# Will this change to a Trainium2 kernel pass its check?

The kernel runs 3 model parts in a row (tinyllama, hgrn, minicpm2) on the 8 cores of one Trainium2 chip. It is written with Tile and Bass and kept as a source tree under src/, which a build step joins into one file. The check builds it, runs it in the instruction-level simulator with the race detector on, and compares the outputs with a reference. The source before the change passes.

## The change

~~~diff
--- a/src/common/exchange.py
+++ b/src/common/exchange.py
@@ -39,9 +39,12 @@
             self.opening.__exit__(None, None, None)
             self._open_next()
     def _settle(self, loose=LOOSE):
-        for key in list(self.unread)[: max(len(self.unread) - loose, 0)]:
-            cc, slot, count, sources = self.unread.pop(key)
-            cc.wait_inc(slot, count, acquire_for_writing=sources, block_collective=True)
+        self.free_sources(*list(self.unread)[: max(len(self.unread) - loose, 0)])
+    def free_sources(self, *names):
+        for name in names:
+            if name in self.unread:
+                cc, slot, count, sources = self.unread.pop(name)
+                cc.wait_inc(slot, count, acquire_for_writing=sources, block_collective=True)
     def finish(self):
         self._settle(0)
     def hold(self, instruction):
--- a/src/hgrn/mlp.py
+++ b/src/hgrn/mlp.py
@@ -3,22 +3,21 @@
 from src.hgrn.config import D, KT, OWNERS
 def row(cx, whole, on_pool=True):
     return norm.gathered_row(cx, cx["sums_allxg2" + whole.name][:OWNERS], D, "row4", (7,), whole.name, on_pool)
-def up(cx, part, ring, early=0):
+def up(cx, part, ring, scale=()):
     x, n = cx["xg2_all" + part.name], part.n
     hid = cx.tile("hid2", [128, 4, n], BF16, part.name)
     ktiles = [(k, x[:, k // 2, (k % 2) * n : (k % 2) * n + n]) for k in range(KT)]
-    waiting = []
     for i in (0, 2):
         ps = cx.bank([128, 2, 2, n], F32, ring)
         for j in range(2):
             for side in range(2):
                 at = side * 512 + (i + j) * 128
                 last = matmul.accumulate(cx, [(ps[:, j, side], lambda k, at=at: cx.stream.ktile("wgu2", k)[:, at : at + 128])], ktiles)
-        waiting.append((i, ps))
-        if i >= 2 * early:
-            for j, ps in waiting:
-                glu.gated(cx, ps[:], cx["row4" + part.name][:], hid[:, j : j + 2, :])
-            waiting = []
+            if j == 0:
+                yield last
+        for _ in scale:
+            pass
+        glu.gated(cx, ps[:], cx["row4" + part.name][:], hid[:, i : i + 2, :])
         yield last
 def down(cx, part, ring):
     hid, n = cx["hid2" + part.name], part.n
--- a/src/minicpm2/plan.py
+++ b/src/minicpm2/plan.py
@@ -26,7 +26,7 @@
 def _down(ins, t):
     return [(t[:], ins["minicpm2_w_down"].rearrange("(k p) n -> p k n", p=120))]
 LOADS = [
-    Load("k_past", "downB", "proj2", _past("minicpm2_k_past")),
+    Load("k_past", "downA", "proj2", _past("minicpm2_k_past")),
     Load("wq3", "tail", "qkv3", by_ktiles(KT, 320, 4, lambda ins: [(at, ins["minicpm2_w_" + x]) for at, x in ((0, "q"), (192, "k"), (256, "v"))])),
     Load("v_past", "tail", "mix", _past("minicpm2_v_past")),
     Load("wp3", "tail", "proj3", rows_192("minicpm2_w_o_own")),
--- a/src/schedule.py
+++ b/src/schedule.py
@@ -14,10 +14,10 @@
 GROUPS = (
     ("mixA", "mixB", "xg1A", "xg1 sums A", "mixC", "xg1B", "xg1 sums B", "xg1C", "xg1 sums C"),
     (
-        "part1A", "y0gA", "y0g sums A", "part1B", "part1C", "y0gB", "y0g sums B", "zA", "y0gC", "y0g sums C", "xg2A",
-        "xg2 sums A", "zB", "zT", "xg2T", "xg2 sums T", "xg2B", "xg2 sums B", "zD", "part2T", "part2A", "x3",
+        "part1A", "y0gA", "y0g sums A", "part1B", "part1C", "y0gB", "y0g sums B", "zA", "y0gC", "y0g sums C", "zB",
+        "xg2A", "zT", "xg2 sums A", "xg2T", "xg2 sums T", "xg2B", "xg2 sums B", "zD", "part2T", "part2A", "x3",
     ),
-    ("xg2D", "xg2 sums D", "m", "y0", "x4", "part2B", "part2D", "y1AB", "y2", "y1C"),
+    ("y0", "xg2D", "xg2 sums D", "m", "part2B", "x4", "part2D", "y1AB", "y2", "y1C"),
 )
 UP, DOWN = (6, 0, 1, 2), (3, 4, 5)
 ORDERED = {getattr(mybir.EngineType, e) for e in ("PE", "Activation", "DVE", "Pool", "SP")}
@@ -35,7 +35,7 @@
         with tc.manual_schedule(engines=ORDERED):
             start(cx)
             tinyllama(cx)
-            minicpm2(cx, hgrn(cx))
+            minicpm2(cx, *hgrn(cx))
             cx.exchange.finish()
 def start(cx):
     consts.warm(cx)
@@ -78,15 +78,16 @@
     some(up, 1)
     some(c, 3)
     some(up, 1)
-    go(c, up, mlp1.down(cx, A, DOWN))
+    go(c, up)
+    cx.stream.feed("k_past")
+    go(mlp1.down(cx, A, DOWN))
     some(scale, 1)
     up, summed = mlp1.up(cx, C, UP, scale), finish1.reduce(cx, A, 3)
     some(up, 2)
     cx.stream.hold(some(up, 1))
     go(summed)
 def hgrn(cx):
-    cx.stream.depth = 2
-    cx.stream.feed("k_past", "wgu2", "wd2")
+    cx.stream.feed("wgu2", "wd2")
     p2.join_ends(cx)
     go(mlp1.down(cx, B, DOWN), mlp1.down(cx, C, DOWN))
     gated, summed, turning = gates.run(cx, A, (6, 0, 1, 2, 4)), finish1.reduce(cx, B, 5), cache.turn(cx, (3, 5))
@@ -95,39 +96,40 @@
     go(gated, summed)
     some(turning, 2)
     go(scan.run(cx, A, [A]), finish1.reduce(cx, C, 3))
-    some(turning, 5)
-    a = project2.run(cx, A, A, 3)
+    some(turning, 6)
+    go(gates.run(cx, B, (6, 0, 1, 2, 4)), scan.run(cx, B, [B]))
+    a, up, sent = project2.run(cx, A, A, 3), mlp2.up(cx, A, (4, 2), mlp2.row(cx, A)), scan.run(cx, C, [TAIL, BODY])
     some(a, 2)
-    go(gates.run(cx, B, (6, 0, 1, 2, 4)), a, scan.run(cx, B, [B]), gates.run(cx, C, (5, 6, 0, 1, 2)))
-    up, sent = mlp2.up(cx, A, (4, 2), early=1), scan.run(cx, C, [TAIL, BODY])
+    go(gates.run(cx, C, (5, 6, 0, 1, 2)))
+    some(sent, 1)
+    qkv3.prepare(cx)
+    go(a, turning)
     some(up, 1)
-    some(sent, 1)
-    scale = mlp2.row(cx, A)
-    some(scale, 1)
-    qkv3.prepare(cx)
-    go(turning, scale, project2.run(cx, TAIL, C, 6), project2.run(cx, B, B, 5), up, sent)
+    go(project2.run(cx, TAIL, C, 6), project2.run(cx, B, B, 5), sent, up)
     few, down, scale = mlp2.few(cx, TAIL, (0, 1)), mlp2.down(cx, A, (2, 3, 4)), mlp2.row(cx, B)
     some(few, 1)
+    cx.stream.depth = 2
     cx.stream.feed("wq3", "v_past", "wp3")
     go(few, down)
     some(scale, 1)
-    go(finish2.reduce(cx, TAIL, TAIL, 5), scale)
-    up = mlp2.up(cx, B, (0, 1))
+    up, stored = mlp2.up(cx, B, (4, 5), scale), finish1.store(cx, 3)
     some(up, 1)
-    return up
-def minicpm2(cx, b):
+    go(finish2.reduce(cx, TAIL, TAIL, 6))
+    some(up, 2)
+    some(stored, 1)
+    return up, stored
+def minicpm2(cx, b, stored):
     asking, scored, mixed = qkv3.run(cx), scores.run(cx), mix.run(cx)
     some(asking, 1)
     cx.stream.feed("wgu3")
     go(project2.run(cx, BODY, C, 6), asking)
     some(scored, 1)
     cx.stream.feed("wd3")
-    go(b, scored, mixed)
-    scale, d, stored = mlp2.row(cx, BODY), mlp2.up(cx, BODY, (4, 5)), finish1.store(cx, 3)
+    go(b, scored, mixed, mlp2.down(cx, B, (4, 5, 6)), stored)
+    scale = mlp2.row(cx, BODY)
     some(scale, 1)
-    go(finish2.reduce(cx, A, A, 1), scale, d)
-    some(stored, 1)
-    go(project3.run(cx), mlp2.down(cx, B, (4, 5, 6)), mlp2.down(cx, BODY, (4, 5, 6)), stored)
+    go(finish2.reduce(cx, A, A, 1), mlp2.up(cx, BODY, (2, 3), scale))
+    go(project3.run(cx), mlp2.down(cx, BODY, (4, 5, 6)))
     raised = mlp3.up(cx)
     some(raised, 12)
     go(finish2.reduce(cx, B, B, 2))
--- a/src/tinyllama/mlp.py
+++ b/src/tinyllama/mlp.py
@@ -1,4 +1,5 @@
 from src.common import glu, matmul, norm, pipeline
+from src.common.chunks import C
 from src.common.ctx import ALU, BF16, F32
 from src.tinyllama.config import D, KT
 from src.tinyllama.plan import join_end
@@ -47,6 +48,8 @@
         yield last
 def down(cx, chunk, ring):
     hid, n = cx["hid1" + chunk.name], chunk.n
+    if chunk is C:
+        cx.exchange.free_sources("part1A")
     part = cx.tile("part1", [128, 8, 2, n], BF16)
     def weights(s, m, k):
         at = s * 256 + m * 128
--- a/src/tinyllama/plan.py
+++ b/src/tinyllama/plan.py
@@ -7,11 +7,11 @@
     ("gain32", 64, "in", "attn"), ("wide", 1536, "in", "attn"), ("table", 1536, "in", "attn"), ("wkv", 4096, "in", "attn"),
     ("raw", 768, "in", "attn", 2), ("both", 1536, "in", "attn", 2), ("turned", 2304, "in", "attn"), ("v", 1152, "in", "attn"),
     ("p", 1536, "in", "attn", 4), ("pT", 1536, "in", "attn", 4),
-    ("mixT", 512, "in", "upB", 3), ("mix_all", 4096, "in", "upB", 3),
+    ("mixT", 512, "in", "downB", 3), ("mix_allA", 4096, "in", "proj"), ("mix_allB", 4096, "in", "proj"), ("mix_allC", 4096, "in", "upB"),
     ("xn1", 1024, "proj", "gatesA", 3), ("xg1", 512, "proj", "gatesA", 3),
     ("xg1_allA", 4096, "in", "upA"), ("xg1_allB", 4096, "in", "upB"), ("xg1_allC", 4096, "in", "upC"),
     ("row2", 512, "upA", "upC", 3), ("hid1A", 1536, "upA", "downA"), ("hid1B", 1536, "upB", "downB"), ("hid1C", 1536, "upC", "downB"),
-    ("part1", 4096, "downA", "gatesB", 3), ("recv1A", 4096, "upA", "upC"), ("recv1B", 4096, "upA", "gatesA"), ("recv1C", 4096, "upA", "gatesA"),
+    ("part1", 4096, "downA", "gatesB", 2), ("recv1A", 4096, "upA", "upC"), ("recv1B", 4096, "upA", "gatesA"), ("recv1C", 4096, "upA", "gatesA"),
     ("y0", 512, "upC", "proj3", 3), ("y0g", 512, "upC", "tail", 3),
     ("y0g_allA", 4096, "upA", "gatesA"), ("y0g_allB", 4096, "upA", "gatesB"), ("y0g_allC", 4096, "upA", "gatesB"),
 ]
~~~

## Review

The change alters exchange settling, SBUF lifetimes, part1 buffer count and the order of steps. How does src/schedule.py order the steps and collective groups before the change?

~~~text
$ cat -n src/schedule.py | sed -n '1,80p'
1	from concourse import bass, mybir
2	from src.common import arena, consts, matmul, vectors
3	from src.common.chunks import A, ALL, B, BODY, C, TAIL
4	from src.common.ctx import BF16, F32, Ctx
5	from src.common.exchange import Exchange
6	from src.common.stream import Stream
7	from src.common.weave import run as go, some
8	from src.tinyllama import plan as p1, inputs, qkv as qkv1, attention, project as project1, mlp as mlp1, finish as finish1
9	from src.hgrn import plan as p2, gates, scan, project as project2, mlp as mlp2, finish as finish2
10	from src.minicpm2 import plan as p3, cache, qkv as qkv3, scores, mix, project as project3, mlp as mlp3, finish as finish3
11	LOADS = vectors.LOADS + p1.LOADS + p2.LOADS + p3.LOADS
12	BUFFERS = consts.BUFFERS + p1.BUFFERS + p2.BUFFERS + p3.BUFFERS + [b for load in LOADS for b in load.buffers()]
13	EXCHANGES = p1.EXCHANGES | p2.EXCHANGES | p3.EXCHANGES
14	GROUPS = (
15	    ("mixA", "mixB", "xg1A", "xg1 sums A", "mixC", "xg1B", "xg1 sums B", "xg1C", "xg1 sums C"),
16	    (
17	        "part1A", "y0gA", "y0g sums A", "part1B", "part1C", "y0gB", "y0g sums B", "zA", "y0gC", "y0g sums C", "xg2A",
18	        "xg2 sums A", "zB", "zT", "xg2T", "xg2 sums T", "xg2B", "xg2 sums B", "zD", "part2T", "part2A", "x3",
19	    ),
20	    ("xg2D", "xg2 sums D", "m", "y0", "x4", "part2B", "part2D", "y1AB", "y2", "y1C"),
21	)
22	UP, DOWN = (6, 0, 1, 2), (3, 4, 5)
23	ORDERED = {getattr(mybir.EngineType, e) for e in ("PE", "Activation", "DVE", "Pool", "SP")}
24	def run(tc, ins, outs):
25	    places = arena.solve(BUFFERS)
26	    with tc.tile_pool(name="arena", bufs=1) as sbuf, tc.psum_pool(name="banks", bufs=1) as psum:
27	        cx = Ctx(tc, dict(ins), outs, sbuf, psum, places)
28	        owned = bass.ds((cx.pid % 6) * 256, 256)
29	        for name in ("hgrn_w_o", "minicpm2_w_o"):
30	            cx.ins[name + "_own"] = cx.ins[name][:, owned]
31	        for name in vectors.OWNED:
32	            cx.ins[name + "_own"] = cx.ins[name][owned]
33	        cx.ins["tinyllama_x_own"] = cx.ins["tinyllama_x"][:, bass.ds(cx.pid * 256, 256)]
34	        cx.stream = Stream(cx, LOADS)
35	        with tc.manual_schedule(engines=ORDERED):
36	            start(cx)
37	            tinyllama(cx)
38	            minicpm2(cx, hgrn(cx))
39	            cx.exchange.finish()
40	def start(cx):
41	    consts.warm(cx)
42	    consts.identity(cx, "ident", BF16)
43	    consts.identity(cx, "ident32", F32)
44	    inputs.load(cx)
45	    cx.stream.feed("vec_rows", "wo1")
46	    cx.stream.feed("wgu1", count=4)
47	    cx.stream.feed("x_own", "own_rows", "bias_o")
48	    cx.stream.feed("wgu1", count=3)
49	    cx.stream.depth = 3
50	    cx.exchange = Exchange(cx, [[(name, EXCHANGES[name]) for name in group] for group in GROUPS])
51	def tinyllama(cx):
52	    consts.build(cx)
53	    qkv1.prepare(cx)
54	    matmul.keep_warm(cx, 7168, 4)
55	    woven = attention.run(cx)
56	    some(woven, 1)
57	    vectors.turn(cx)
58	    gates.prepare(cx)
59	    a, b, c = (project1.run(cx, chunk, n) for n, chunk in enumerate(ALL))
60	    cx.stream.hold(some(a, 1))
61	    cx.stream.feed("wgu1", count=2)
62	    go(a, woven)
63	    some(b, 3)
64	    up, scale = mlp1.up_by_rows(cx, A, (3, 4, 5)), mlp1.row(cx, A)
65	    cx.stream.hold(some(up, 1))
66	    cx.stream.feed("wgu1", "wd1", "wg2", "wp2")
67	    go(b)
68	    some(up, 6)
69	    some(scale, 1)
70	    some(up, 3)
71	    go(scale)
72	    scale = mlp1.row(cx, B)
73	    some(up, 2)
74	    some(scale, 1)
75	    some(up, 2)
76	    go(scale, up)
77	    up, scale = mlp1.up(cx, B, UP), mlp1.row(cx, C)
78	    some(up, 1)
79	    some(c, 3)
80	    some(up, 1)
~~~

How does src/common/exchange.py open groups, count arrivals and wait for the sources to be read?

~~~text
$ cat -n src/common/exchange.py | sed -n '1,80p'
1	from concourse import mybir
2	from concourse.replica_groups import get_cc_xor_peer_info
3	from src.common.ctx import F32
4	GROUPS = [list(range(8))]
5	ARMS = 256
6	FROM_ALL = "recv3"
7	DRAM = "dram"
8	SLOTS = 64
9	LOOSE = 6
10	ROWS = "R p f -> S p R f"
11	class Exchange:
12	    def __init__(self, cx, groups):
13	        self.cx, self.groups, self.at, self.todo, self.unread = cx, groups, -1, [], {}
14	        self._open_next()
15	    def _open_next(self):
16	        self.at += 1
17	        if self.at == len(self.groups):
18	            return
19	        cx, group = self.cx, self.groups[self.at]
20	        self.todo = [name for name, _ in group]
21	        self._settle()
22	        landing = [self._landing(*tile) for _, tiles in group for tile in tiles]
23	        slots = SLOTS if self.at == 0 else 2 * len(group)
24	        self.opening = cx.tc.collective(replica_groups=GROUPS, shared_outs=landing, sems=slots, stream=f"group{self.at % 2}")
25	        self.cc = self.opening.__enter__()
26	        self.free = list(self.cc.sems)
27	    def _landing(self, buffer, chunk, shape, dtype):
28	        cx = self.cx
29	        if buffer != DRAM:
30	            tile = cx.tile(buffer, shape, dtype, chunk)
31	            if buffer == FROM_ALL:
32	                cx.nc.gpsimd.memset(tile[:], 0.0)
33	            return tile[:]
34	        cx.live[DRAM + chunk] = cx.nc.dram_tensor(f"landing_{chunk}", list(shape), dtype)
35	        return cx[DRAM + chunk][:, :, :]
36	    def _sent(self, name):
37	        assert self.todo.pop(0) == name, name
38	        if not self.todo:
39	            self.opening.__exit__(None, None, None)
40	            self._open_next()
41	    def _settle(self, loose=LOOSE):
42	        for key in list(self.unread)[: max(len(self.unread) - loose, 0)]:
43	            cc, slot, count, sources = self.unread.pop(key)
44	            cc.wait_inc(slot, count, acquire_for_writing=sources, block_collective=True)
45	    def finish(self):
46	        self._settle(0)
47	    def hold(self, instruction):
48	        cx = self.cx
49	        gate = cx.nc.gpsimd.memset(cx.tile("tiny", [1, 1], F32)[:], 0.0)
50	        how = mybir.DependencyInfo(mybir.DependencyClass.Sync, mybir.DependencyReason.DATA)
51	        cx.tc.add_manual_dep(gate.ins, instruction.ins.name, how, reason="one exchange after the other")
52	    def send(self, name, parts, form="repeat"):
53	        assert self.todo[0] == name, (self.todo, name)
54	        self._settle()
55	        cc, arrived, read = self.cc, self.free.pop(), self.free.pop()
56	        total = 0
57	        for dst, src, pattern in parts:
58	            total += cc.remote_dma_broadcast_einops(dst, src, remote_sem=arrived, local_sem=read, **{form: pattern})
59	        cc.wait_inc(arrived, total, acquire=[dst for dst, _, _ in parts])
60	        count = len(parts) * self.cx.nc.gpsimd.remote_dma_broadcast_local_sem_inc
61	        self.unread[name] = (cc, read, count, [src for _, src, _ in parts])
62	        self._sent(name)
63	    def send_192(self, name, full, half, sent_full, sent_half):
64	        self.send(name, [(full, sent_full, ROWS), (half[0:64, 1:9], sent_half, ROWS), (half[64:128, 0:8], sent_half, ROWS)])
65	    def send_words(self, name, dst, src):
66	        self.send(name, [(dst[:].bitcast(F32), src[:].bitcast(F32), ROWS)])
67	    def send_to_rank0(self, name, dst, slot, src):
68	        assert self.todo[0] == name, (self.todo, name)
69	        cx, cc, arrived = self.cx, self.cc, self.free.pop()
70	        for arm in cx.tc.SwitchCoreId([mybir.EngineType.Pool], n=ARMS):
71	            rank = arm.logical % 8
72	            peer = _route(arm, rank, 0)
73	            for to, what in zip(slot(rank), src):
74	                cc.remote_dma(to, what, remote_sem=arrived, pid=peer.peer_pid, routing_id=peer.peer_routing_id, dma_engine_mask=peer.peer_dma_mask)
75	            if rank == 0:
76	                engines = len(src) * sum(bin(_route(arm, r, 0).peer_dma_mask).count("1") for r in range(8))
77	                cc.wait_inc(arrived, engines, acquire=[dst])
78	        self._sent(name)
79	def _route(arm, sender, receiver):
80	    return get_cc_xor_peer_info(arm.logical - arm.logical % 8 + sender, sender ^ receiver, node_id_4=arm.node_id_4)
~~~

Exchange.send appends its wait for the read of its sources to unread, and _settle leaves at most six such entries outstanding before each send adds its own. Where does mlp1.down take its part1 tile and send it?

~~~text
$ cat -n src/tinyllama/mlp.py | sed -n '1,58p'
1	from src.common import glu, matmul, norm, pipeline
2	from src.common.ctx import ALU, BF16, F32
3	from src.tinyllama.config import D, KT
4	from src.tinyllama.plan import join_end
5	W = "wgu1"
6	def _tiles(i):
7	    return [(0, 640)] if i == 5 else [(0, i * 128), (1, 768 + i * 128)]
8	def row(cx, chunk):
9	    return norm.gathered_row(cx, cx["sums_allxg1" + chunk.name][:], D, "row2", (7,), chunk.name)
10	def _hidden(cx, chunk):
11	    hid = cx.tile("hid1", [128, 6, chunk.n], BF16, chunk.name)
12	    cx.nc.gpsimd.memset(hid[64:128, 5, :], 0.0)
13	    return hid
14	def _gated(cx, i, ps, row, hid):
15	    if i == 4:
16	        glu.gated(cx, ps[:, 0:1], row[:], hid[:, 4:5, :])
17	        glu.gated_split(cx, ps[:, 1, 0], row[:], hid[0:64, 5, :])
18	    else:
19	        glu.gated(cx, ps[:], row[:], hid[:, i : i + 2, :])
20	def up_by_rows(cx, chunk, ring):
21	    x, n = cx["xg1_all" + chunk.name], chunk.n
22	    hid = _hidden(cx, chunk)
23	    banks = [cx.bank([128, 2, 2, n], F32, (bank,)) for bank in ring]
24	    for k in range(KT):
25	        rhs = x[:, k // 2, (k % 2) * n : (k % 2) * n + n]
26	        join_end(cx, k)
27	        for i in range(6):
28	            tiles = _tiles(i)
29	            for side, at in tiles:
30	                start, stop = k == 0 and i % 2 == side == 0, k == KT - 1 and i % 2 == 1 and side == tiles[-1][0]
31	                last = cx.nc.tensor.matmul(banks[i // 2][:, i % 2, side], lhsT=cx.stream.ktile(W, k)[:, at : at + 128], rhs=rhs, start=start, stop=stop)
32	        yield last
33	    for i, ps in zip((0, 2, 4), banks):
34	        _gated(cx, i, ps, cx["row2" + chunk.name], hid)
35	def up(cx, chunk, ring, scale=()):
36	    x, n = cx["xg1_all" + chunk.name], chunk.n
37	    hid = _hidden(cx, chunk)
38	    ktiles = [(k, x[:, k // 2, (k % 2) * n : (k % 2) * n + n]) for k in range(KT)]
39	    for i in (0, 2, 4):
40	        ps = cx.bank([128, 2, 2, n], F32, ring)
41	        for j in range(2):
42	            for side, at in _tiles(i + j):
43	                last = matmul.accumulate(cx, [(ps[:, j, side], lambda k, at=at: cx.stream.ktile(W, k)[:, at : at + 128])], ktiles)
44	        for _ in scale:
45	            pass
46	        _gated(cx, i, ps, cx["row2" + chunk.name], hid)
47	        yield last
48	def down(cx, chunk, ring):
49	    hid, n = cx["hid1" + chunk.name], chunk.n
50	    part = cx.tile("part1", [128, 8, 2, n], BF16)
51	    def weights(s, m, k):
52	        at = s * 256 + m * 128
53	        return cx.stream.ktile("wd1", k)[:, at : at + 128]
54	    used = [hid, *cx.stream.arrived["wd1"]]
55	    pipeline.sums(cx, "down1", [128, 2, n], ring, 8, [(k, hid[:, k, :]) for k in range(6)], weights, used, (part, lambda s: part[:, s]))
56	    recv = cx["recv1" + chunk.name]
57	    cx.exchange.send("part1" + chunk.name, [(recv[:], part[:].rearrange("p s m t -> p s (m t)"), "R p S f -> S p R f")], form="rearrange")
58	    yield
~~~

What phases do the buffers of src/tinyllama/plan.py name, and which exchanges land where?

~~~text
$ cat -n src/tinyllama/plan.py | sed -n '1,66p'
1	from src.common.chunks import ALL
2	from src.common.ctx import BF16, F32
3	from src.common.stream import Load, by_ktiles
4	from src.tinyllama.config import HIDDEN, KT, TT
5	BUFFERS = [
6	    ("junk", 4096, "in", "attn"), ("h1", 12288, "in", "attn"),
7	    ("gain32", 64, "in", "attn"), ("wide", 1536, "in", "attn"), ("table", 1536, "in", "attn"), ("wkv", 4096, "in", "attn"),
8	    ("raw", 768, "in", "attn", 2), ("both", 1536, "in", "attn", 2), ("turned", 2304, "in", "attn"), ("v", 1152, "in", "attn"),
9	    ("p", 1536, "in", "attn", 4), ("pT", 1536, "in", "attn", 4),
10	    ("mixT", 512, "in", "upB", 3), ("mix_all", 4096, "in", "upB", 3),
11	    ("xn1", 1024, "proj", "gatesA", 3), ("xg1", 512, "proj", "gatesA", 3),
12	    ("xg1_allA", 4096, "in", "upA"), ("xg1_allB", 4096, "in", "upB"), ("xg1_allC", 4096, "in", "upC"),
13	    ("row2", 512, "upA", "upC", 3), ("hid1A", 1536, "upA", "downA"), ("hid1B", 1536, "upB", "downB"), ("hid1C", 1536, "upC", "downB"),
14	    ("part1", 4096, "downA", "gatesB", 3), ("recv1A", 4096, "upA", "upC"), ("recv1B", 4096, "upA", "gatesA"), ("recv1C", 4096, "upA", "gatesA"),
15	    ("y0", 512, "upC", "proj3", 3), ("y0g", 512, "upC", "tail", 3),
16	    ("y0g_allA", 4096, "upA", "gatesA"), ("y0g_allB", 4096, "upA", "gatesB"), ("y0g_allC", 4096, "upA", "gatesB"),
17	]
18	def _p_major(name, chunk):
19	    def piece(k):
20	        def fill(ins, t):
21	            return [(t[:], ins[name].rearrange("(p kt) n -> p kt n", kt=KT)[:, k : k + chunk])]
22	        return fill
23	    return piece
24	def _kv_piece(ins, t):
25	    return [(t[:, i], ins["tinyllama_w_" + x].rearrange("(p kt) n -> p kt n", kt=KT)) for i, x in enumerate("kv")]
26	def _down_last(ins, t):
27	    return [(t[0:64, 0], ins["tinyllama_w_down"][640:704])]
28	def _pad(nc, t):
29	    nc.vector.memset(t[64:128, 0], 0.0)
30	_down = by_ktiles(5, 2048, 1, lambda ins: [(0, ins["tinyllama_w_down"][0:640])])
31	def _x_piece(tile):
32	    def fill(ins, t):
33	        return [(t[:], ins["tinyllama_x"][tile * 128 : tile * 128 + 128])]
34	    return fill
35	def _gain(ins, t):
36	    return [(t[:], ins["tinyllama_g_a"].rearrange("(p kt) -> p kt", kt=KT))]
37	def _angles(ins, t):
38	    return [(t[:, i], ins["tinyllama_" + x].rearrange("(t p) e -> p t e", p=128)) for i, x in enumerate(("cos", "sin"))]
39	def _own(ins, t):
40	    return [(t[:], ins["tinyllama_x_own"].rearrange("(t p) d -> p t d", p=128))]
41	LOADS = [
42	    Load("gain1", "in", "attn", [([128, KT], _gain)]),
43	    Load("angles", "in", "attn", [([128, 2, TT, 32], _angles)]),
44	    Load("x_own", "in", "upB", [([128, TT, 256], _own)]),
45	    Load("x1", "in", "attn", [([128, 2048], _x_piece(tile)) for tile in range(TT)]),
46	    Load("raw_kv", "in", "attn", [([128, 2, KT, 64], _kv_piece)]),
47	    Load("wq", "in", "attn", [([128, 4, 256], _p_major("tinyllama_w_q", 4)(k)) for k in range(0, KT, 4)]),
48	    Load("wo1", "in", "upB", by_ktiles(KT, 256, 4, lambda ins: [(0, ins["tinyllama_w_o"])])),
49	    Load("wgu1", "in", "upC", by_ktiles(KT, 2 * HIDDEN + 64, 1, lambda ins: [(0, ins["tinyllama_w_gate"]), (HIDDEN + 64, ins["tinyllama_w_up"])])),
50	    Load("wd1", "proj", "downB", _down + [([128, 1, 2048], _down_last, _pad)]),
51	]
52	def join_end(cx, k):
53	    t = cx.stream.arrived["wgu1"][k]
54	    cx.nc.scalar.copy(t[:, :, HIDDEN : HIDDEN + 64], t[:, :, 2 * HIDDEN :])
55	def _third(c):
56	    every = [128, 8, 2 * c.n]
57	    return {
58	        "mix": [("mix_all", c.name, every, BF16)],
59	        "xg1": [("xg1_all", c.name, every, BF16)],
60	        "xg1 sums ": [("sums_all", "xg1" + c.name, [8, c.n], F32)],
61	        "part1": [("recv1", c.name, every, BF16)],
62	        "y0g": [("y0g_all", c.name, every, BF16)],
63	        "y0g sums ": [("sums_all", "y0g" + c.name, [8, c.n], F32)],
64	    }
65	EXCHANGES = {name + c.name: tiles for c in ALL for name, tiles in _third(c).items()}
66	EXCHANGES["y0"] = [("dram", "y0", [8, 128, 768], BF16)]
~~~

How does src/common/arena.py place buffers from their phase names, and does it refuse an overflow?

~~~text
$ cat -n src/common/arena.py | sed -n '1,33p'
1	import random
2	from src.common.timeline import STAGE
3	LIMIT = 207 * 1024
4	ALIGN = 32
5	TRIES = 4000
6	def solve(buffers):
7	    rows = []
8	    for name, size, first, last, *slots in buffers:
9	        step, slots = -(-size // ALIGN) * ALIGN, slots[0] if slots else 1
10	        rows.append((step * slots, name, STAGE[first], STAGE[last], step, slots))
11	    assert len({r[1] for r in rows}) == len(rows), "two buffers share a name"
12	    tops = []
13	    for seed in range(TRIES):
14	        shuffle = random.Random(seed)
15	        weight = {r[1]: r[0] * (r[3] - r[2] + 2) * shuffle.uniform(0.4, 1.0) for r in rows}
16	        places, top = _place(sorted(rows, key=lambda r: (-weight[r[1]], r[1])))
17	        if top <= LIMIT:
18	            return places
19	        tops.append(top)
20	    raise AssertionError(f"no room: {min(tops)}; needed by stage {_needed(rows)}")
21	def _place(rows):
22	    placed, places = [], {}
23	    for total, name, first, last, step, slots in rows:
24	        at = 0
25	        for low, high in sorted((o, o + t) for o, t, f, l in placed if f <= last and first <= l):
26	            if at + total <= low:
27	                break
28	            at = max(at, high)
29	        placed.append((at, total, first, last))
30	        places[name] = (at, step, slots)
31	    return places, max(o + t for o, t, _, _ in placed)
32	def _needed(rows):
33	    return {stage: sum(r[0] for r in rows if r[2] <= n <= r[3]) for stage, n in STAGE.items()}
~~~

How do cx.tile and cx.bank in src/common/ctx.py map names to memory?

~~~text
$ cat -n src/common/ctx.py | sed -n '1,28p'
1	from concourse import mybir
2	BF16, F32, I32 = mybir.dt.bfloat16, mybir.dt.float32, mybir.dt.int32
3	ALU, ACT = mybir.AluOpType, mybir.ActivationFunctionType
4	BANK = 2048
5	class Ctx:
6	    def __init__(self, tc, ins, outs, sbuf, psum, places):
7	        self.tc, self.nc, self.ins, self.outs = tc, tc.nc, ins, outs
8	        self.sbuf, self.psum, self.places = sbuf, psum, places
9	        self.live, self.turns = {}, {}
10	        self.pid = self.nc.sync.partition_id()
11	    def tile(self, name, shape, dtype, chunk=""):
12	        place = name + chunk if name + chunk in self.places else name
13	        offset, step, slots = self.places[place]
14	        turn = self.turns.get(place, 0)
15	        self.turns[place] = turn + 1
16	        size = 2 if dtype == BF16 else 4
17	        for n in shape[1:]:
18	            size *= n
19	        assert size <= step, f"{name}: {size} bytes in a buffer of {step}"
20	        t = self.sbuf.tile(list(shape), dtype, offset=offset + (turn % slots) * step, name=f"{name}{turn}")
21	        self.live[name + chunk] = t
22	        return t
23	    def __getitem__(self, name):
24	        return self.live[name]
25	    def bank(self, shape, dtype, ring):
26	        turn = self.turns.get(ring, 0)
27	        self.turns[ring] = turn + 1
28	        return self.psum.tile(list(shape), dtype, offset=ring[turn % len(ring)] * BANK, name=f"bank{ring[turn % len(ring)]}")
~~~

The files show that arena.solve overlaps buffers by stage ranges, and that cx.tile does not check that the old holder is finished. Open hazards: early reuse of part1 slots, mixT, k_past at downA, banks, stored and y0 order, six loose reads. In which order does the timeline put the stages?

~~~text
$ cat -n src/common/timeline.py | sed -n '1,14p'
1	NAMES = (
2	    "in", "attn",
3	    "proj",
4	    "upA", "upB", "downA", "upC",
5	    "downB",
6	    "gatesA",
7	    "gatesB",
8	    "proj2",
9	    "tail",
10	    "qkv3", "scores", "mix", "proj3",
11	    "up3", "fin3",
12	)
13	STAGE = {name: n for n, name in enumerate(NAMES)}
14	FIRST, LAST = NAMES[0], NAMES[-1]
~~~

Where do mlp2.up, few and down yield and allocate tiles?

~~~text
$ cat -n src/hgrn/mlp.py | sed -n '1,64p'
1	from src.common import glu, matmul, norm, pipeline
2	from src.common.ctx import ACT, ALU, BF16, F32
3	from src.hgrn.config import D, KT, OWNERS
4	def row(cx, whole, on_pool=True):
5	    return norm.gathered_row(cx, cx["sums_allxg2" + whole.name][:OWNERS], D, "row4", (7,), whole.name, on_pool)
6	def up(cx, part, ring, early=0):
7	    x, n = cx["xg2_all" + part.name], part.n
8	    hid = cx.tile("hid2", [128, 4, n], BF16, part.name)
9	    ktiles = [(k, x[:, k // 2, (k % 2) * n : (k % 2) * n + n]) for k in range(KT)]
10	    waiting = []
11	    for i in (0, 2):
12	        ps = cx.bank([128, 2, 2, n], F32, ring)
13	        for j in range(2):
14	            for side in range(2):
15	                at = side * 512 + (i + j) * 128
16	                last = matmul.accumulate(cx, [(ps[:, j, side], lambda k, at=at: cx.stream.ktile("wgu2", k)[:, at : at + 128])], ktiles)
17	        waiting.append((i, ps))
18	        if i >= 2 * early:
19	            for j, ps in waiting:
20	                glu.gated(cx, ps[:], cx["row4" + part.name][:], hid[:, j : j + 2, :])
21	            waiting = []
22	        yield last
23	def down(cx, part, ring):
24	    hid, n = cx["hid2" + part.name], part.n
25	    out = cx.tile("part2", [128, 8, 2, n], BF16, part.name)
26	    cx.nc.gpsimd.memset(out[:, OWNERS:], 0.0)
27	    def weights(s, m, k):
28	        at = s * 256 + m * 128
29	        return cx.stream.ktile("wd2", k)[:, at : at + 128]
30	    used = [hid, *cx.stream.arrived["wd2"]]
31	    pipeline.sums(cx, "down2", [128, 2, n], ring, OWNERS, [(k, hid[:, k, :]) for k in range(4)], weights, used, (out, lambda s: out[:, s]))
32	    yield
33	    _send(cx, part, out)
34	    yield
35	def _send(cx, part, out):
36	    recv = cx["recv2" + part.name]
37	    cx.exchange.send("part2" + part.name, [(recv[:], out[:].rearrange("p s m t -> p s (m t)"), "R p S f -> S p R f")], form="rearrange")
38	def few(cx, part, banks):
39	    nc, x, n, scale = cx.nc, cx["xg2_all" + part.name], part.n, row(cx, part)
40	    hid = cx.tile("hid2", [128, 4, n], BF16, part.name)
41	    ktiles = [(k, x[:, k // 2, (k % 2) * n : (k % 2) * n + n]) for k in range(KT)]
42	    ps = cx.bank([128, 2, 4, n], F32, (banks[0],))
43	    for tile in range(8):
44	        side, i = tile // 4, tile % 4
45	        if tile in (1, 7):
46	            next(scale)
47	        at = side * 512 + i * 128
48	        last = matmul.accumulate(cx, [(ps[:, side, i], lambda k: cx.stream.ktile("wgu2", k)[:, at : at + 128])], ktiles)
49	    by = cx["row4" + part.name][:].unsqueeze(1).to_broadcast([128, 8, n])
50	    pre, side = cx.tile("pre", [128, 2, 4, n], F32), cx.tile("side", [128, 4, n], BF16)
51	    nc.vector.tensor_tensor(out=pre[:].rearrange("p s i t -> p (s i) t"), in0=ps[:].rearrange("p s i t -> p (s i) t"), in1=by, op=ALU.mult)
52	    nc.scalar.activation(out=side[:], in_=pre[:, 0], func=ACT.Silu)
53	    nc.vector.tensor_tensor(out=hid[:], in0=side[:], in1=pre[:, 1], op=ALU.mult)
54	    yield last
55	    out = cx.tile("part2", [128, 8, 2, n], BF16, part.name)
56	    nc.gpsimd.memset(out[:, OWNERS:], 0.0)
57	    ps = cx.bank([128, OWNERS, 2, n], F32, (banks[1],))
58	    for s in range(OWNERS):
59	        for m in range(2):
60	            at = s * 256 + m * 128
61	            matmul.accumulate(cx, [(ps[:, s, m], lambda k: cx.stream.ktile("wd2", k)[:, at : at + 128])], [(k, hid[:, k, :]) for k in range(4)])
62	    nc.vector.tensor_copy(out[:, :OWNERS], ps[:])
63	    _send(cx, part, out)
64	    yield
~~~

mlp2.up in the change stops after j == 0, so a bank of its ring (4 for A, 4 or 5 for B) stays half accumulated while other steps run. Open: banks, part1 slots, k_past overlay, order of sends. When does src/hgrn/project.py allocate, send and yield?

~~~text
$ cat -n src/hgrn/project.py | sed -n '1,20p'
1	from src.common import matmul, residual
2	from src.common.chunks import within
3	from src.common.ctx import F32
4	from src.tinyllama.project import kept
5	def run(cx, chunk, whole, bank):
6	    nc, n = cx.nc, chunk.n
7	    y = cx["y0" + whole.name][:, :, within(chunk, whole)]
8	    ps = cx.bank([128, 2, n], F32, (bank,))
9	    nc.tensor.matmul(ps[:], lhsT=cx["ident"][:], rhs=y, start=True, stop=False)
10	    for m in range(2):
11	        nc.tensor.matmul(ps[:, m], lhsT=cx.stream.arrived["bias_o"][0][:, m * 128 : m * 128 + 128], rhs=cx["ones_row"][:, :n], start=False, stop=False)
12	    targets = [(ps[:, m], lambda k, m=m: cx.stream.ktile("wp2", k)[:, m * 128 : m * 128 + 128]) for m in range(2)]
13	    last = matmul.accumulate(cx, targets, ktiles(cx["z_full" + chunk.name], cx["z_half" + chunk.name]), first=False)
14	    yield last
15	    residual.gather(cx, chunk, kept(cx, chunk, ps, "hgrn_g_m", "xg2", "xn2"), "xg2")
16	    yield
17	    residual.send_sums(cx, chunk, "xg2")
18	    yield
19	def ktiles(full, half):
20	    return [(k, full[:, k, :]) for k in range(8)] + [(8 + j, half[:, 2 * j + 1, :]) for j in range(4)]
~~~

Which gate tiles does src/hgrn/scan.py read, and which tiles does it take?

~~~text
$ grep -rnE . src/hgrn/scan.py
1:from src.common.chunks import within
2:from src.common.ctx import ALU, BF16, F32
3:def run(cx, chunk, parts):
4:    nc, n, sent = cx.nc, chunk.n, []
5:    before = cx.live.get("trails", [None, None])
6:    trails = []
7:    for (keep, feed, side), last in zip(cx["channels" + chunk.name], before):
8:        rows = keep.shape[0]
9:        trail, z = cx.tile("trail", [rows, n], F32), cx.tile("z", [rows, n], BF16)
10:        start = 0.0 if last is None else last[:, -1:]
11:        nc.vector.tensor_tensor_scan(out=trail[:], data0=keep[:], data1=feed[:], initial=start, op0=ALU.mult, op1=ALU.add)
12:        nc.vector.tensor_tensor(out=z[:], in0=trail[:], in1=side[:], op=ALU.mult)
13:        sent.append(z)
14:        trails.append(trail)
15:    cx.live["trails"] = trails
16:    for part in parts:
17:        tokens, name = within(part, chunk), part.name
18:        cx.exchange.send_192("z" + name, cx["z_full" + name], cx["z_half" + name], *(z[:, tokens] for z in sent))
19:        yield
~~~

project2.run sends xg2, then sums, one unit each, so those parts of the new GROUPS order match; gates C uses banks 5, 6, 0, 1, 2 before mlp2.up A takes bank 4. Still open: banks 4 and 5 held by mlp2.up B, mix_allB readers, source waits. Which banks and tiles do the layer-3 steps take?

~~~text
$ grep -rnE 'cx\.bank\(|yield|exchange\.send|reduce_received|gathered_row\(|with_gain|kept\(|_place\(|pipeline\.sums|cx\.tile\("(m4|xn3|sq3|p3|spread3|mA)' src/minicpm2
src/minicpm2/mix.py:7:    ps = cx.bank([128, BLOCKS, ROWS], BF16, (0,))
src/minicpm2/mix.py:10:    spread = cx.tile("spread3", [ROWS, SEQS], BF16)
src/minicpm2/mix.py:12:    new = cx.bank([SEQS, ROWS], BF16, (1,))
src/minicpm2/mix.py:17:    yield
src/minicpm2/mix.py:18:    out = cx.bank([128, 6, 64], F32, (6,))
src/minicpm2/mix.py:26:    yield
src/minicpm2/mix.py:30:    m4 = cx.tile("m4", [128, 6, 64], BF16)
src/minicpm2/mix.py:32:    ps = cx.bank([64, 6, 128], BF16, (0,))
src/minicpm2/mix.py:35:    mA, mB = cx.tile("mA", [128, SEQS], BF16), cx.tile("mB", [64, SEQS], BF16)
src/minicpm2/mix.py:39:    cx.exchange.send_192("m", cx["m_full"], cx["m_half"], mA[:], mB[:])
src/minicpm2/mlp.py:8:    gate, lift = (cx.bank([SEQS, HIDDEN], F32, (n,)) for n in (4, 5))
src/minicpm2/mlp.py:12:        yield last
src/minicpm2/mlp.py:16:    ps = cx.bank([120, 4, SEQS], BF16, (6,))
src/minicpm2/mlp.py:20:    yield
src/minicpm2/mlp.py:23:    ps = cx.bank([128, 384], F32, (0,))
src/minicpm2/mlp.py:29:    yield
src/minicpm2/project.py:8:    banks = [cx.bank([128, SEQS], F32, (1 + m,)) for m in range(2)]
src/minicpm2/project.py:12:    yield
src/minicpm2/project.py:13:    xn, x4 = cx.tile("xn3", [128, 2, SEQS], F32), cx["x4"]
src/minicpm2/project.py:14:    sq = cx.tile("sq3", [128, 2, SEQS], BF16)
src/minicpm2/project.py:20:    cx.exchange.send_words("x4", cx["x4_all"], x4)
src/minicpm2/project.py:21:    yield
src/minicpm2/finish.py:7:    cx.exchange.send_to_rank0("y2", recv[:], lambda r: [recv[rows, r] for rows in groups], [cx["part3"][rows] for rows in groups])
src/minicpm2/finish.py:8:    yield
src/minicpm2/finish.py:9:    ps = cx.bank([128, 384], F32, (1,))
src/minicpm2/finish.py:23:    yield
src/minicpm2/cache.py:9:        ps = cx.bank([128, BLOCKS * 128], BF16, ring)
src/minicpm2/cache.py:14:        yield
src/minicpm2/scores.py:6:    ps = cx.bank([ROWS, 1024], F32, (2,))
src/minicpm2/scores.py:10:    p = cx.tile("p3", [ROWS, 642], BF16)
src/minicpm2/scores.py:12:    yield
src/minicpm2/qkv.py:27:    ps = cx.bank([SEQS, 320], F32, (0,))
src/minicpm2/qkv.py:34:    yield last
src/minicpm2/qkv.py:35:    _place(cx, turned)
src/minicpm2/qkv.py:47:def _place(cx, turned):
src/minicpm2/qkv.py:49:    ps = cx.bank([64, 4, SEQS], BF16, (1,))
~~~

Layer-3 steps leave banks 4 and 5 alone while mlp2.up B is open: cache.turn, given the ring (3, 5), has ended by then, and mlp3.up, which takes 4 and 5, comes after. Still open: mix_allB, whose last stage becomes proj while project1.run B ends after hid1A is taken. In which unit does src/tinyllama/project.py read mix_all?

~~~text
$ grep -rnE . src/tinyllama/project.py
1:from src.common import matmul, residual
2:from src.common.ctx import ACT, BF16, F32
3:from src.tinyllama.config import KT
4:def run(cx, chunk, bank):
5:    nc, mix, own, n = cx.nc, cx["mix_all" + chunk.name], cx.stream.arrived["x_own"][0], chunk.n
6:    ps = cx.bank([128, 2, n], F32, (bank,))
7:    for m in range(2):
8:        nc.tensor.matmul(ps[:, m], lhsT=own[:, chunk.lo // 128, m * 128 : m * 128 + 128], rhs=cx["ident"][:], start=m == 0, stop=False)
9:    targets = [(ps[:, m], lambda k, m=m: cx.stream.ktile("wo1", k)[:, m * 128 : m * 128 + 128]) for m in range(2)]
10:    ktiles = [(k, mix[:, k // 2, (k % 2) * n : (k % 2) * n + n]) for k in range(KT)]
11:    yield matmul.accumulate(cx, targets, ktiles[:1], first=False, last=False)
12:    last = matmul.accumulate(cx, targets, ktiles[1:], first=False)
13:    sent = kept(cx, chunk, ps, "tinyllama_g_m", "xg1", "xn1")
14:    yield last
15:    residual.gather(cx, chunk, sent, "xg1")
16:    yield
17:    residual.send_sums(cx, chunk, "xg1")
18:    yield
19:def kept(cx, chunk, ps, gain, name, to):
20:    nc, n = cx.nc, chunk.n
21:    sent = residual.with_gain(cx, chunk, ps[:], gain, name)
22:    sq, xn = cx.tile("sq", [128, 2, n], BF16, name + chunk.name), cx.tile(to, [128, 2, n], F32, chunk.name)
23:    nc.scalar.activation(out=sq[:], in_=ps[:], func=ACT.Square)
24:    nc.scalar.copy(xn[:], ps[:])
25:    return sent
~~~

mix_all is read before the second yield of project1.run, which some(b, 3) passes before hid1A is taken, so it outlasts its use. Placement by arena.solve and the changed depth stay open. Does the changed kernel pass the check?

## Verdict

1. The change feeds k_past before mlp1.down A, cuts part1 to two slots, reorders sends, stops mlp2.up after j == 0 and stores y0 early.
2. part1: C reuses the slot of A. Before, it had a third slot; now free_sources executes the wait on the read count of part1A, with its own semaphore from free.pop (exchange.py 55), before the tile is taken.
3. k_past at downA: what ends by upB is read by then. The reads of mixT for chunks A and B are settled at xg1C and xg1 sums C, that for chunk C at y0g sums A, and mixT now lasts to downB. mix_allA and mix_allB are read before the second yield of project1.run (project.py 10-14), ahead of hid1A.
4. Orders: the programme sends zB, xg2A, zT, xg2 sums A, and later y0, xg2D, xg2 sums D, m, part2B, x4, part2D, as GROUPS lists.
5. Banks: 4 is free after gates B, and TAIL and B use 6 and 5. Banks 4 and 5 of up B meet 0 to 3, 6 and 7 (qkv.py 27, 49; scores.py 6; reduce in 6; sums and scale in 7).
6. Open: whether arena.solve finds room, and the depth going from 3 to 2. The load at downA and upC seems near that of the old upA, so room is likely. The weightiest risk is this placement; it likely comes out well.

Forecast: passes.

## The check

~~~text
tile_stack_tinyllama_hgrn_minicpm2.py: 42 modules, 1575 lines
Relative error of output 0 in the simulator: 5.338e-03
Relative error of output 1 in the simulator: 7.062e-03
Relative error of output 2 in the simulator: 7.231e-03
1 passed
~~~

## What the pass rests on

The changed kernel passed, and relative errors stay at or below 7.231e-03. Its third part1 buffer is gone, so the early wait of free_sources likely carries the most. What does wait_inc in lib/concourse/tile.py do under block_collective=True?

~~~text
$ cat -n lib/concourse/tile.py | sed -n '730,808p'
(library or docs, not printed)
~~~

Where does the library speak of a tile slot being waited for, and of an access after its release?

~~~text
$ grep -rnE 'waiting for tile slot|overlap.*offset|offset=.*release|release.*last (use|access|reader)|after (it was |its )?release' lib/concourse
(nothing)
~~~

The grep for release phrases printed nothing. Under block_collective=True, the wait that wait_inc declares on a block's own semaphore is run by Pool (tile.py 746-747). What happens to an access through a tile whose place another tile has taken?

~~~text
$ grep -rnE '(tile slot|released|overlapping|stale|overlap).*(tile|offset|slot|release)' lib/concourse/tile.py
(nothing)
~~~

Does a docs page say what becomes of an access through a tile after its slot is taken anew?

~~~text
$ grep -rnE '(slot|offset|released?).*(deadlock|waits? for|use after|later access|still)' docs
(library or docs, not printed)
~~~

The docs grep pointed to docs/trainium-docs/programming-models/02-tile.md line 48, on tiles placed by hand that overlap; the tile.py grep printed nothing. Which accesses does the first write of a new part1 tile wait for, and what becomes of a source whose read is announced only later?

~~~text
$ cat -n docs/trainium-docs/programming-models/02-tile.md | sed -n '46,54p'
(library or docs, not printed)
~~~

Line 48 of 02-tile.md says that the first write of an overlapping tile waits for the last use of the earlier tile on its bytes; it does not say whether a wait named later in the program counts as a use. If it counts, does removing the call in mlp1.down close a cycle on Pool?

free_sources("part1A") names the source of part1A as read before chunk C takes the third part1 tile, which lies in slot 0 because part1 now has two slots. Without the call, _settle names that source only at a send after part1C. The first write of the new tile likely waits for that last use, while Pool, which likely issues in programme order, keeps that wait behind the send of part1C, which needs the new tile written. Tile's scheduler should likely stop at the build with a deadlock on the tile slot.

~~~diff
--- a/src/tinyllama/mlp.py
+++ b/src/tinyllama/mlp.py
@@ -48,8 +48,6 @@
         yield last
 def down(cx, chunk, ring):
     hid, n = cx["hid1" + chunk.name], chunk.n
-    if chunk is C:
-        cx.exchange.free_sources("part1A")
     part = cx.tile("part1", [128, 8, 2, n], BF16)
     def weights(s, m, k):
         at = s * 256 + m * 128
~~~

deadlock: the build likely stops in Tile's scheduler, with the third part1 tile waiting for a slot or release of the first one, whose read wait stands on Pool behind the send of part1C.

~~~text
tile_stack_tinyllama_hgrn_minicpm2.py: 42 modules, 1573 lines
E   concourse.bass_interp.DeadlockException: Deadlock detected!
E   Tile wq3.00_3310 (needed by I-6962, InstRemoteWaitInc from src/common/stream.py:39) is waiting for a slot of tag 'offset=51264 bytes=2560 bufs=1 align_bytes=32' of pool 'arena' (bufs=1); all of that tag's slots are held by wg2.40_1024.
E   Tile part12_2193 (needed by I-6943, InstRemoteWaitInc from src/common/pipeline.py:10) is waiting for a slot of tag 'offset=0 bytes=4096 bufs=1 align_bytes=32' of pool 'arena' (bufs=1); all of that tag's slots are held by part10_1599.
E   If the tiles on a line above must be live at the same time, raise bufs= for their tag or give some of them another tag.
E   If tiles on the same bytes must be live at the same time, give one of them other bytes, for example with offset= or a larger ring window.
Core 0 deadlocked waiting for tile slot wq3.00_3310 (space=SB, bytes=327680, tag=Some("offset=51264 bytes=2560 bufs=1 align_bytes=32_arena_95")) in I-6962
Core 0 deadlocked waiting for tile slot part12_2193 (space=SB, bytes=524288, tag=Some("offset=0 bytes=4096 bufs=1 align_bytes=32_arena_95")) in I-6943
(cores stuck: [0]; every core's waits and its program are in check.log)
1 failed
~~~

## Why

In src/tinyllama/plan.py the change cuts part1 to two slots, so the third part1 tile returns to the slot of the first. In src/tinyllama/mlp.py, down calls free_sources("part1A") for chunk C before taking that tile; without the call, _settle reaches this read wait at the send of zA, after part1C, whose source is the new tile. Removing only the call ended the build in a deadlock of Tile's scheduler: part12 waited for a slot held by part10. The message also names wq3 waiting on wg2; no run isolates that, the send order, the lifetimes of k_past and mix, the banks or the feed depth.

Here the kernel held when the third part1 tile had its own slot, or shared one with part1A's read wait placed before it, and failed when it shared one without that earlier wait.

Read before the verdict: src/schedule.py:1-80, src/common/exchange.py:1-80, src/tinyllama/mlp.py:1-58, src/tinyllama/plan.py:1-66, src/common/arena.py:1-33, src/common/ctx.py:1-28, src/common/timeline.py:1-14, src/hgrn/mlp.py:1-64, src/hgrn/project.py:1-20.
